# Will this change to a Trainium2 kernel pass its check?

The kernel runs 3 model parts in a row (whispd, granmoe, helium) on the 8 cores of one Trainium2 chip. It is written with Tile and Bass and kept as a source tree under src/, which a build step joins into one file. The check builds it, runs it in the instruction-level simulator with the race detector on, and compares the outputs with a reference. The source before the change passes.

## The change

~~~diff
--- a/src/schedule.py
+++ b/src/schedule.py
@@ -56,7 +56,9 @@
     cross_kv.values_copied(k, 0)
     qkv.queries(k, index)
     qkv.keys(k, index)
+    biases.values(k)
     qkv.values(k, index)
+    warm.spin(k, 4, bank=0)
     self_attn.scores(k)
     self_attn.maxima(k)
     cross_kv.turned(k, 1, index)
@@ -64,7 +66,7 @@
     consts.below_keys(k, 0, 4)
     warm.spin(k, 6, bank=0)
     self_attn.rows(k)
-    biases.values(k)
+    biases.values_kept(k)
     self_attn.shift(k)
     warm.spin(k, 5, bank=0)
     self_attn.mix(k)
--- a/src/whispd/biases.py
+++ b/src/whispd/biases.py
@@ -20,8 +20,9 @@
     for n, first in enumerate((B_CV, B_V)):
         last = row(k.pe, bank[:, 192 * n : 192 * n + 192], t.ones[0:1, 0:128], t.rows[0:1, first : first + 192], opens=n == 0)
     last.then_inc(k.sem("bias.pe"), 1)
+def values_kept(k):
     wait(k, k.dve, ("bias.pe", 2))
-    k.dve.tensor_copy(out=t.v_bias[:].rearrange("p n v -> p (n v)"), in_=bank[:, 0:384]).then_inc(k.sem("bias.dve"), 1)
+    k.dve.tensor_copy(out=k.t.v_bias[:].rearrange("p n v -> p (n v)"), in_=k.ps[1][:, 0:384]).then_inc(k.sem("bias.dve"), 1)
 def keys_out(k, out, bank, n, width, sem):
     t, dve = k.t, k.dve
     both = bank[0:E, 0 : 2 * width].rearrange("e (h r) -> e h r", h=2)
~~~

## Review

The diff splits biases.values in two and moves its PE half ahead of qkv.values in src/schedule.py, with a new warm.spin(k, 4, bank=0). What order of calls surrounds the two hunks, and which stages run between the moved matmuls and the copy values_kept?

~~~text
$ cat -n src/schedule.py | sed -n '25,100p'
25	    stream.issue(k, every)
26	    tables.logs(k)
27	    k.locate()
28	    wait(k, k.pe, ("consts.warm", 1))
29	    warm.spin(k, 32, bank=3, on=k.t.turn_all)
30	    vectors.fetch(k, k.pool, "values", loads.group(k, "values"))
31	    consts.emit(k)
32	    vectors.fetch(k, k.pool, "out", loads.below_x(k))
33	    exchange.meet(k)
34	    for name in ("cross", "mlp"):
35	        vectors.fetch(k, k.pool, name, loads.group(k, name))
36	def whispd(k, index):
37	    self_attention(k, index)
38	    cross_attention(k, index)
39	    feed_forward(k, index)
40	def self_attention(k, index):
41	    t = k.t
42	    wait(k, k.pe, ("consts.pool", 1), ("consts.dve", 2))
43	    norms.statistics(k, index)
44	    norms.normalize(k)
45	    cross_kv.turned(k, 0, index)
46	    cross_kv.lifted(k, 0)
47	    norms.first_gains(k)
48	    norms.turn_in(k)
49	    cross_kv.product_keys(k, 0, index)
50	    qkv.seed(k)
51	    biases.keys(k)
52	    consts.around_values(k)
53	    biases.keys_kept(k)
54	    cross_kv.keys_copied(k, 0)
55	    cross_kv.product_values(k, 0, index)
56	    cross_kv.values_copied(k, 0)
57	    qkv.queries(k, index)
58	    qkv.keys(k, index)
59	    qkv.values(k, index)
60	    self_attn.scores(k)
61	    self_attn.maxima(k)
62	    cross_kv.turned(k, 1, index)
63	    cross_kv.lifted(k, 1)
64	    consts.below_keys(k, 0, 4)
65	    warm.spin(k, 6, bank=0)
66	    self_attn.rows(k)
67	    biases.values(k)
68	    self_attn.shift(k)
69	    warm.spin(k, 5, bank=0)
70	    self_attn.mix(k)
71	    cross_kv.product_keys(k, 1, index)
72	    warm.spin(k, 8, bank=3)
73	    self_attn.turned(k)
74	    cross_kv.keys_copied(k, 1)
75	    out_proj.gather(k, "heads", t.mix_t, t.mix_all, ("self.dve", 7))
76	    source_tiles(k, index)
77	    out_proj.project(k, "heads", index, "wo", t.mix_all)
78	def source_tiles(k, index):
79	    for i in range(1, 6):
80	        if i < 5:
81	            cross_kv.turned(k, i + 1, index)
82	            cross_kv.lifted(k, i + 1)
83	        if i > 1:
84	            cross_kv.product_keys(k, i, index)
85	            cross_kv.keys_copied(k, i)
86	        cross_kv.product_values(k, i, index)
87	        cross_kv.values_copied(k, i)
88	        if i < 5:
89	            consts.below_keys(k, 2 * i + 2, 2 * i + 4)
90	        if i == 2:
91	            out_proj.seed_x(k, index)
92	        if i != 2:
93	            cross_kv.piece(k, max(i - 2, 0))
94	        if i == 4:
95	            cross_q.seed(k)
96	    norms.other_gains(k)
97	def cross_attention(k, index):
98	    t = k.t
99	    wait(k, k.pe, ("kv.keys", 12))
100	    warm.spin(k, 38, bank=6)
~~~

Between the moved matmuls and values_kept now run qkv.values, a spin on bank 0, scores, maxima, turned(k, 1), lifted(k, 1), below_keys, another spin on bank 0 and rows. Which bank, waits and row sources does biases.values use?

~~~text
$ cat -n src/whispd/biases.py | sed -n '1,50p'
1	from src.common.kinds import ADD
2	from src.common.matmul import row
3	from src.common.order import wait
4	from src.whispd.config import B_CK, B_CV, B_K, B_V, E
5	def keys(k):
6	    t, bank = k.t, k.ps[5]
7	    for n, first in enumerate((B_CK, B_K)):
8	        for h in range(3):
9	            at, column = E if h == 1 else 0, 3 * n + h
10	            last = row(k.pe, bank[at : at + E, column : column + 1], t.rows[0:1, first + h * E : first + h * E + E], t.ones[0:1, 0:1], opens=column < 2)
11	    last.then_inc(k.sem("bias.pe"), 1)
12	def keys_kept(k):
13	    wait(k, k.dve, ("bias.pe", 1))
14	    by_head = k.ps[5][:, 0:6].rearrange("e (n h) -> e n h", n=2)
15	    for some, heads in ((slice(0, E), slice(0, 3, 2)), (slice(E, 2 * E), slice(1, 2))):
16	        k.dve.tensor_copy(out=k.t.k_bias[some, :, heads], in_=by_head[some, :, heads]).then_inc(k.sem("bias.dve"), 1)
17	def values(k):
18	    t, bank = k.t, k.ps[1]
19	    wait(k, k.pe, ("vec.values", 32))
20	    for n, first in enumerate((B_CV, B_V)):
21	        last = row(k.pe, bank[:, 192 * n : 192 * n + 192], t.ones[0:1, 0:128], t.rows[0:1, first : first + 192], opens=n == 0)
22	    last.then_inc(k.sem("bias.pe"), 1)
23	    wait(k, k.dve, ("bias.pe", 2))
24	    k.dve.tensor_copy(out=t.v_bias[:].rearrange("p n v -> p (n v)"), in_=bank[:, 0:384]).then_inc(k.sem("bias.dve"), 1)
25	def keys_out(k, out, bank, n, width, sem):
26	    t, dve = k.t, k.dve
27	    both = bank[0:E, 0 : 2 * width].rearrange("e (h r) -> e h r", h=2)
28	    wide = t.k_bias[0:E, n, 0:3:2].rearrange("e (h o) -> e h o", o=1).broadcast_to([E, 2, width])
29	    dve.tensor_tensor(out=out[:, 0:3:2, :], in0=both, in1=wide, op=ADD).then_inc(sem, 1)
30	    dve.tensor_scalar(out=out[:, 1, :], in0=bank[E : 2 * E, 0:width], scalar1=t.k_bias[E : 2 * E, n, 1:2], scalar2=None, op0=ADD).then_inc(sem, 1)
~~~

biases.values writes k.ps[1], columns 0 to 384, from the PE after vec.values 32, and the DVE copy waits for bias.pe 2. Which lines of src/ index k.ps, so that the other users of bank 1 and of bank 0 can be listed?

~~~text
$ grep -rnE '\bps\[|k\.ps\b' src
src/common/warm.py:4:        k.pe.matmul(k.ps[bank][:, 0:128], lhsT=on[:], rhs=on[:], start=True, stop=True, skip_group_check=True)
src/whispd/cross_attn.py:15:    bank = k.ps[2 + n % RING]
src/whispd/cross_attn.py:32:    src = k.ps[4][E : E + 1, h * 96 : h * 96 + 96]
src/whispd/cross_attn.py:40:    copy(out=k.t.queries_c[E : E + 1, h, :], in_=k.ps[4][E : E + 1, h * 96 : h * 96 + 96]).then_inc(k.sem("cross.row"), 1)
src/whispd/cross_attn.py:43:    bank = k.ps[SHIFTED[u % 2]]
src/whispd/cross_attn.py:53:    return k.ps[3 if h == HEADS - 1 else 6][0:ROWS, h * WIDE : h * WIDE + WIDE]
src/whispd/cross_attn.py:101:        mixed = by_head(k.ps[bank][0:ROWS, 0 : HEADS * WIDE])[:, some, :]
src/whispd/cross_q.py:10:    for i, (out, cols) in enumerate(pair_and_third(k.ps[4], 96)):
src/whispd/cross_q.py:13:    t, ps = k.t, k.ps[4]
src/whispd/cross_q.py:23:    k.act.copy(out=t.queries_c[0:E, 0:3:2, :], in_=ps[0:E, 0:192].rearrange("e (h q) -> e h q", h=2)).then_inc(k.sem("cq.act"), 1)
src/whispd/cross_q.py:24:    k.act.copy(out=t.queries_c[0:E, 1, :], in_=ps[E : 2 * E, 0:96]).then_inc(k.sem("cq.act"), 1)
src/whispd/cross_kv.py:26:    t, ps, mem_t = k.t, k.ps[KEYS[i]], k.t.mem_t[:, i % 2]
src/whispd/cross_kv.py:38:    chain(k.pe, k.ps[VALUES[i]][:, 0:192], [(mem_t[:, c, :], t.wcv[:, c, :]) for c in range(6)], opens=True).then_inc(k.sem("kv.pv"), 1)
src/whispd/cross_kv.py:41:    biases.keys_out(k, k.t.keys_c[0:E, i], k.ps[KEYS[i]], 0, 128, k.sem("kv.keys"))
src/whispd/cross_kv.py:44:    by_head = k.ps[VALUES[i]][:, 0:192].rearrange("r (h e) -> r h e", h=HEADS)
src/whispd/handover.py:29:            last = chain(k.pe, k.ps[bank][:, OWN * s : OWN * s + OWN], [(t.slices[:, first : first + 127 * step + 1 : step], t.fold24[:])], opens=s == 0)
src/whispd/handover.py:32:        k.dve.tensor_copy(out=t.own_t[:, lo:hi, :].rearrange("p s j -> p (s j)"), in_=k.ps[bank][:, 0 : OWN * (hi - lo)]).then_inc(k.sem("hand.t"), 1)
src/whispd/handover.py:37:        chain(k.pe, k.ps[bank][0:OWN, 0 : hi - lo], [(t.fold24[:], t.slices[:, lo:hi])], opens=True).then_inc(k.sem("hand.pe"), 1)
src/whispd/handover.py:40:    k.act.copy(out=t.own[:, 0:512], in_=k.ps[3][0:OWN, :]).then_inc(k.sem("hand.act"), 1)
src/whispd/handover.py:42:    k.dve.tensor_copy(out=t.own[:, 512:768], in_=k.ps[1][0:OWN, 0:256]).then_inc(k.sem("hand.dve"), 1)
src/whispd/mlp.py:15:    return k.ps[4 + m // 3][:, m % 3 * 96 : m % 3 * 96 + 96]
src/whispd/mlp.py:30:        k.act.activation(out=t.hid_t[:, 3 * i : 3 * i + 3, :], in_=k.ps[4 + i][:, 0:288].rearrange("f (m q) -> f m q", m=3), func=FN.Gelu_apprx_tanh).then_inc(k.sem("mlp.act"), 1)
src/whispd/mlp.py:34:        k.act.mul(k.t.quarter_x[:, lo:hi], k.ps[bank][0:ROWS, 0 : hi - lo], 0.25).then_inc(k.sem("mlp.quarter"), 1)
src/whispd/mlp.py:38:        row(k.pe, k.ps[6 + bank][0:ROWS, 0 : hi - lo], t.quarter[0:1, 0:96], t.rows[0:1, B_DOWN + lo : B_DOWN + hi], opens=True)
src/whispd/mlp.py:44:            last = chain(k.pe, k.ps[6 + bank][0:ROWS, 0 : hi - lo], [(t.hid_t[:, m, :], t.wdown[:, m, lo:hi])])
src/whispd/mlp.py:48:        k.dve.tensor_tensor(out=t.part[:, lo:hi], in0=k.ps[6 + bank][0:ROWS, 0 : hi - lo], in1=t.quarter_x[:, lo:hi], op=ADD).then_inc(k.sem("mlp.part"), 1)
src/whispd/biases.py:6:    t, bank = k.t, k.ps[5]
src/whispd/biases.py:14:    by_head = k.ps[5][:, 0:6].rearrange("e (n h) -> e n h", n=2)
src/whispd/biases.py:18:    t, bank = k.t, k.ps[1]
src/whispd/self_attn.py:9:    t, ps, pe = k.t, k.ps, k.pe
src/whispd/self_attn.py:15:        chain(pe, ps[bank][0:ROWS, 0 : n * 192].rearrange("q (h r) -> q h r", h=n), [(ident, wide)], opens=True)
src/whispd/self_attn.py:17:            last = chain(pe, ps[bank][0:ROWS, i * 192 : i * 192 + 192], [(t.queries[:, h, :], t.keys[:, h, :])])
src/whispd/self_attn.py:20:    t, ps = k.t, k.ps
src/whispd/self_attn.py:23:    softmax.negated_max(k.dve, t.neg[:, 0:2], ps[4][0:ROWS, 0:384].rearrange("q (h r) -> q h r", h=2)).then_inc(dve, 1)
src/whispd/self_attn.py:25:    softmax.negated_max(k.dve, t.neg[:, 2:3], ps[2][0:ROWS, 0:192]).then_inc(dve, 1)
src/whispd/self_attn.py:27:    t, ps, pe = k.t, k.ps, k.pe
src/whispd/self_attn.py:31:        last = softmax.max_row(pe, ps[5][E : E + 1, h * 96 : h * 96 + 96], t.neg[:, h : h + 1], t.ident)
src/whispd/self_attn.py:34:    k.act.copy(out=t.queries[E : E + 1], in_=ps[5][E : E + 1, 0:288].rearrange("e (h q) -> e h q", h=3)).then_inc(k.sem("self.act"), 1)
src/whispd/self_attn.py:36:    t, ps, pe = k.t, k.ps, k.pe
src/whispd/self_attn.py:41:        chain(pe, ps[bank][0:ROWS, 0:288].rearrange("r (h q) -> r h q", h=3), [(t.ident[0:ROWS, 0:ROWS], hidden)], opens=True)
(96 lines in all)
~~~

The grep printed 40 of 96 lines, so its list is partial; it shows scores on banks given by a loop, rows on bank 5, cross_kv by tables KEYS and VALUES. Which banks do those tables and turned take, and what do values_copied and product_values read and wait for?

~~~text
$ cat -n src/whispd/cross_kv.py | sed -n '1,60p'
1	from src.common import exchange
2	from src.common.matmul import chain
3	from src.common.order import wait
4	from src.common.stream import need
5	from src.common.transpose import turn
6	from src.whispd import biases
7	from src.whispd.config import E, HEADS, WIDE
8	from src.whispd.qkv import pair_and_third
9	OWN = 6
10	PIECES = ((0, 2, 0), (2, 4, 1), (4, 5, 1), (5, 6, 1))
11	ARRIVED = [2 * exchange.ACROSS * sum(n == m for _, _, m in PIECES) for n in (0, 1)]
12	KEYS = (6, 0, 6, 5, 6, 5)
13	VALUES = (0, 2, 3, 2, 3, 2)
14	def values(t, i):
15	    return t.values_c[:, i, 0 : HEADS * WIDE].rearrange("p (h e) -> p h e", h=HEADS)
16	def turned(k, i, index):
17	    t = k.t
18	    need(k, k.pe, index, f"mem.{(0, 1, 1, 3, 3, 3)[i]}")
19	    wait(k, k.pe, ("kv.mem_t", i))
20	    turn(k.pe, [(k.pb[7][:, c * 128 : c * 128 + 128], t.mem[:, i, c:768:6]) for c in range(6)], t.ident).then_inc(k.sem("kv.turned"), 1)
21	def lifted(k, i):
22	    t = k.t
23	    wait(k, k.act, ("kv.turned", i + 1), ("kv.pv", max(i - 1, 0)))
24	    k.act.copy(out=t.mem_t[:, i % 2], in_=k.pb[7][:, 0:768].rearrange("p (c r) -> p c r", c=6)).then_inc(k.sem("kv.mem_t"), 1)
25	def product_keys(k, i, index):
26	    t, ps, mem_t = k.t, k.ps[KEYS[i]], k.t.mem_t[:, i % 2]
27	    if i == 0:
28	        need(k, k.pe, index, "wck.0")
29	    wait(k, k.pe, ("kv.keys", max(2 * i - 2, 0)), ("kv.mem_t", i + 1))
30	    for n, (out, cols) in enumerate(pair_and_third(ps, 128)):
31	        last = chain(k.pe, out, [(t.wck[:, c, cols], mem_t[:, c, :]) for c in range(6)], opens=n == 0)
32	    last.then_inc(k.sem("kv.pk"), 1)
33	def product_values(k, i, index):
34	    t, mem_t = k.t, k.t.mem_t[:, i % 2]
35	    if i == 0:
36	        need(k, k.pe, index, "wcv.0")
37	    wait(k, k.pe, ("kv.vals", max(i - 1, 0)), ("kv.mem_t", i + 1))
38	    chain(k.pe, k.ps[VALUES[i]][:, 0:192], [(mem_t[:, c, :], t.wcv[:, c, :]) for c in range(6)], opens=True).then_inc(k.sem("kv.pv"), 1)
39	def keys_copied(k, i):
40	    wait(k, k.dve, ("kv.pk", i + 1), ("bias.dve", 2))
41	    biases.keys_out(k, k.t.keys_c[0:E, i], k.ps[KEYS[i]], 0, 128, k.sem("kv.keys"))
42	def values_copied(k, i):
43	    wait(k, k.act, ("kv.pv", i + 1), *((("consts.dve", 3),) if i == 0 else ()))
44	    by_head = k.ps[VALUES[i]][:, 0:192].rearrange("r (h e) -> r h e", h=HEADS)
45	    k.act.copy(out=values(k.t, i)[:, :, 0:E], in_=by_head).then_inc(k.sem("kv.vals"), 1)
46	def piece(k, n):
47	    t, (lo, hi, count) = k.t, PIECES[n]
48	    wait(k, k.pool, ("kv.keys", 2 * hi), ("kv.vals", hi))
49	    flat = lambda ap: ap.rearrange("p i h e -> p (i h e)")
50	    exchange.across_halves(k, f"kv.in{count}", [
51	        (flat(t.keys_c[0:E, OWN + lo : OWN + hi]), flat(t.keys_c[0:E, lo:hi])),
52	        tuple(t.values_c[:, a + lo : a + hi].rearrange("p i w -> p (i w)") for a in (OWN, 0)),
53	    ])
~~~

The same partial grep points to src/whispd/self_attn.py for scores, maxima, rows and shift, which run around the moved work. Which banks does each write, and for which semaphores does the PE or DVE wait there?

~~~text
$ cat -n src/whispd/self_attn.py | sed -n '1,75p'
1	from src.common import softmax
2	from src.common.kinds import ds
3	from src.common.matmul import chain
4	from src.common.order import wait
5	from src.common.transpose import turn
6	from src.whispd.config import E, HEADS, ROWS, SCALE, WIDE
7	SHIFTED = (4, 2)
8	def scores(k):
9	    t, ps, pe = k.t, k.ps, k.pe
10	    ident = t.ident[0:ROWS, 0:ROWS]
11	    wait(k, pe, ("consts.pool", 3), ("consts.dve", 3), ("qkv.act", 2), ("qkv.dve", 2))
12	    for bank, heads in ((4, (0, 1)), (2, (2,))):
13	        n = len(heads)
14	        wide = t.mask[:, ds(k.at.pe_mask, 192)].rearrange("q (o r) -> q o r", o=1).broadcast_to([ROWS, n, 192])
15	        chain(pe, ps[bank][0:ROWS, 0 : n * 192].rearrange("q (h r) -> q h r", h=n), [(ident, wide)], opens=True)
16	        for i, h in enumerate(heads):
17	            last = chain(pe, ps[bank][0:ROWS, i * 192 : i * 192 + 192], [(t.queries[:, h, :], t.keys[:, h, :])])
18	        last.then_inc(k.sem("self.pe"), 1)
19	def maxima(k):
20	    t, ps = k.t, k.ps
21	    done, dve = k.sem("self.pe"), k.sem("self.dve")
22	    k.dve.wait_ge(done, 1)
23	    softmax.negated_max(k.dve, t.neg[:, 0:2], ps[4][0:ROWS, 0:384].rearrange("q (h r) -> q h r", h=2)).then_inc(dve, 1)
24	    k.dve.wait_ge(done, 2)
25	    softmax.negated_max(k.dve, t.neg[:, 2:3], ps[2][0:ROWS, 0:192]).then_inc(dve, 1)
26	def rows(k):
27	    t, ps, pe = k.t, k.ps, k.pe
28	    done = k.sem("self.pe")
29	    wait(k, pe, ("self.dve", 2))
30	    for h in range(HEADS):
31	        last = softmax.max_row(pe, ps[5][E : E + 1, h * 96 : h * 96 + 96], t.neg[:, h : h + 1], t.ident)
32	    last.then_inc(done, 1)
33	    k.act.wait_ge(done, 3)
34	    k.act.copy(out=t.queries[E : E + 1], in_=ps[5][E : E + 1, 0:288].rearrange("e (h q) -> e h q", h=3)).then_inc(k.sem("self.act"), 1)
35	def shift(k):
36	    t, ps, pe = k.t, k.ps, k.pe
37	    done = k.sem("self.pe")
38	    strip = t.mask_t[:].rearrange("r j q -> r (j q)")
39	    for j, bank in enumerate(SHIFTED):
40	        hidden = strip[:, ds(k.at.pe_mask + 96 * j, 96)].rearrange("r (o q) -> r o q", o=1).broadcast_to([ROWS, HEADS, 96])
41	        chain(pe, ps[bank][0:ROWS, 0:288].rearrange("r (h q) -> r h q", h=3), [(t.ident[0:ROWS, 0:ROWS], hidden)], opens=True)
42	    wait(k, pe, ("self.act", 1))
43	    for j, bank in enumerate(SHIFTED):
44	        for h in range(HEADS):
45	            last = chain(pe, ps[bank][0:ROWS, h * 96 : h * 96 + 96], [(t.keys[:, h, j * 96 : j * 96 + 96], t.queries[:, h, :])])
46	        last.then_inc(done, 1)
47	        k.act.wait_ge(done, 4 + j)
48	        softmax.weights(k.act, t.probs[:, j, :], ps[bank][0:ROWS, 0:288], SCALE).then_inc(k.sem("self.act"), 1)
49	def mix(k):
50	    t, ps, pe = k.t, k.ps, k.pe
51	    done = k.sem("self.pe")
52	    wait(k, pe, ("qkv.act", 3))
53	    for j in range(2):
54	        wait(k, pe, ("self.act", 2 + j))
55	        for h in range(HEADS):
56	            last = chain(pe, ps[5][0:ROWS, h * WIDE : h * WIDE + WIDE], [(t.probs[:, j, h * 96 : h * 96 + 96], t.values[:, j, h, :])], opens=j == 0 and h == 0)
57	    last.then_inc(done, 1)
58	    wait(k, k.dve, ("self.pe", 6), ("bias.dve", 3))
59	    mixed = ps[5][0:ROWS, 0 : HEADS * WIDE].rearrange("q (h e) -> q h e", h=HEADS)
60	    softmax.divide(k.dve, t.mixed[:].rearrange("q (h e) -> q h e", h=HEADS), mixed, t.inverse[:], k.sem("self.dve"), 2, t.v_bias[0:ROWS, 1, :])
61	def turned(k):
62	    t, done = k.t, k.sem("self.pe")
63	    wait(k, k.pe, ("self.dve", 6))
64	    turn(k.pe, [(k.pb[4][0:32, j * 96 : j * 96 + 96], t.mixed[:, j:192:6]) for j in range(6)], t.ident).then_inc(done, 1)
65	    k.dve.wait_ge(done, 7)
66	    k.dve.tensor_copy(out=t.mix_t[:], in_=k.pb[4][0:32, 0:576]).then_inc(k.sem("self.dve"), 1)
~~~

Bank 0: product_values(0) fills it (VALUES[0] = 0, cross_kv.py:38), ACT reads it at lines 42-45; scores waits for qkv.act 2 and uses banks 4 and 2. The diff puts biases.values ahead of qkv.values and a bank 0 spin between qkv.values and scores. What do the functions of src/whispd/qkv.py wait for and which banks do they use?

~~~text
$ grep -rnE . src/whispd/qkv.py
1:from src.common.kinds import ds
2:from src.common.matmul import chain, row
3:from src.common.order import wait
4:from src.common.prenorm import ORDER, ready
5:from src.common.stream import need
6:from src.whispd import biases
7:from src.whispd.config import B_Q, E, ROWS
8:def pair_and_third(bank, n):
9:    return ((bank[:, 0:n], slice(0, 2 * E)), (bank[0:E, n : 2 * n], slice(2 * E, 3 * E)))
10:def seed(k):
11:    wait(k, k.pe, ("vec.keys", 48))
12:    for i, (out, cols) in enumerate(pair_and_third(k.ps[4], ROWS)):
13:        row(k.pe, out, k.t.rows[0:1, B_Q + cols.start : B_Q + cols.stop], k.t.ones[0:1, 0:ROWS], opens=i == 0)
14:def queries(k, index):
15:    t, act, bank = k.t, k.sem("qkv.act"), k.ps[4]
16:    need(k, k.pe, index, "wq.0")
17:    mine = ds(k.at.pe_rows, ROWS)
18:    for out, cols in pair_and_third(bank, ROWS):
19:        for c in ORDER:
20:            if cols.start == 0:
21:                ready(k, k.pe, "ln_a", c)
22:            last = chain(k.pe, out, [(t.wq[:, c, cols], t.h_t[:, c, mine])])
23:    last.then_inc(k.sem("qkv.pe"), 1)
24:    k.act.wait_ge(k.sem("qkv.pe"), 1)
25:    k.act.copy(out=t.queries[0:E, 0:3:2, :], in_=bank[0:E, 0 : 2 * ROWS].rearrange("e (h q) -> e h q", h=2)).then_inc(act, 1)
26:    k.act.copy(out=t.queries[0:E, 1, :], in_=bank[E : 2 * E, 0:ROWS]).then_inc(act, 1)
27:def keys(k, index):
28:    t, pe = k.t, k.pe
29:    need(k, pe, index, "wk.0")
30:    for i, (out, cols) in enumerate(pair_and_third(k.ps[2], 2 * ROWS)):
31:        last = chain(pe, out, [(t.wk[:, c, cols], t.h_t[:, c, :]) for c in range(6)], opens=i == 0)
32:    last.then_inc(k.sem("qkv.pe"), 1)
33:    wait(k, k.dve, ("qkv.pe", 2), ("bias.dve", 2))
34:    biases.keys_out(k, t.keys[0:E], k.ps[2], 1, 2 * ROWS, k.sem("qkv.dve"))
35:def values(k, index):
36:    t, pe, bank = k.t, k.pe, k.ps[3]
37:    need(k, pe, index, "wv.0")
38:    for j in range(2):
39:        last = chain(pe, bank[0:ROWS, j * 192 : j * 192 + 192], [(t.h_t[:, c, j * 96 : j * 96 + 96], t.wv[:, c, :]) for c in range(6)], opens=j == 0)
40:    last.then_inc(k.sem("qkv.pe"), 1)
(42 lines in all)
~~~

What warm.spin, called by the diff with 4 and bank=0, waits for is still open; src/common/warm.py:4 writes columns 0 to 128 of its bank. Does any wait on the PE stand in warm.py before that matmul?

~~~text
$ grep -rnE . src/common/warm.py
1:def spin(k, count, bank=7, on=None):
2:    on = k.t.ident if on is None else on
3:    for _ in range(count):
4:        k.pe.matmul(k.ps[bank][:, 0:128], lhsT=on[:], rhs=on[:], start=True, stop=True, skip_group_check=True)
~~~

warm.py has no wait, so the new spin relies on earlier PE waits: need, ready and vec.values. No wait on kv.vals stands in the printed qkv lines. What do wait in order.py, need in stream.py and ready in prenorm.py lower to, and can one of them reach values_copied(0)?

~~~text
$ grep -rnE 'def (wait|need|ready|issue|normalize)\b|wait_ge|kv\.vals|vec\.values|bias\.(pe|dve)|"ln_a|ln_a' src
src/pace.py:4:    ("wup.5", 8, (("kv.vals", 6),)),
src/common/stream.py:8:    engine.wait_ge(slot(k, i), 16 * (i // RING + 1))
src/common/stream.py:9:def issue(k, loads, first=0, end=None):
src/common/stream.py:15:            k.sp.wait_ge(k.sem(name), count)
src/common/stream.py:26:def need(k, engine, index, name):
src/common/order.py:1:def wait(k, engine, *conditions):
src/common/order.py:3:        engine.wait_ge(k.sem(name), count)
src/common/exchange.py:22:    k.pool.wait_ge(k.sem("own"), n - 1)
src/common/exchange.py:34:            k.pool.wait_ge(k.sem("own"), own)
src/common/exchange.py:43:    engine.wait_ge(k.sem(name), count)
src/common/exchange.py:46:        engine.wait_ge(k.sem(name + ".left"), count)
src/common/exchange.py:63:            k.pool.wait_ge(k.sem("blank"), i)
src/common/exchange.py:65:            k.pool.wait_ge(k.sem("blank"), i + 1)
src/common/softmax.py:13:    dve.wait_ge(sem, at + 1)
src/common/prenorm.py:12:        k.dve.wait_ge(d, 3 * i + 2)
src/common/prenorm.py:19:    k.act.wait_ge(a, 2 * i + 1)
src/common/prenorm.py:21:def normalize(k, name, tiles):
src/common/prenorm.py:24:        k.dve.wait_ge(k.sem(name + ".act"), 2 * i + 2)
src/common/prenorm.py:31:    k.dve.wait_ge(k.sem(name + ".act"), 2)
src/common/prenorm.py:47:    k.dve.wait_ge(k.sem(name + ".pe"), 1)
src/common/prenorm.py:51:    k.act.wait_ge(k.sem(name + ".pe"), 2)
src/common/prenorm.py:60:def ready(k, engine, name, c):
src/common/prenorm.py:61:    engine.wait_ge(k.sem(name + (".lo" if c < 3 else ".hi")), c % 3 + 1)
src/whispd/cross_attn.py:23:    k.dve.wait_ge(k.sem("cross.s"), n + 1)
src/whispd/cross_attn.py:27:        k.dve.wait_ge(k.sem("cross.max"), n + 1)
src/whispd/cross_attn.py:37:    engine.wait_ge(k.sem("cross.r"), h + 1)
src/whispd/cross_attn.py:39:        engine.wait_ge(k.sem("cross.row"), h)
src/whispd/cross_attn.py:44:    wait(k, k.pe, ("cross.exp", u - 1) if u >= 2 else ("kv.vals", 6))
src/whispd/cross_attn.py:49:    k.act.wait_ge(k.sem("cross.st"), u + 1)
src/whispd/cross_q.py:22:    k.act.wait_ge(k.sem("cq.pe"), 1)
src/whispd/cross_kv.py:37:    wait(k, k.pe, ("kv.vals", max(i - 1, 0)), ("kv.mem_t", i + 1))
src/whispd/cross_kv.py:40:    wait(k, k.dve, ("kv.pk", i + 1), ("bias.dve", 2))
src/whispd/cross_kv.py:45:    k.act.copy(out=values(k.t, i)[:, :, 0:E], in_=by_head).then_inc(k.sem("kv.vals"), 1)
src/whispd/cross_kv.py:48:    wait(k, k.pool, ("kv.keys", 2 * hi), ("kv.vals", hi))
src/whispd/biases.py:11:    last.then_inc(k.sem("bias.pe"), 1)
src/whispd/biases.py:13:    wait(k, k.dve, ("bias.pe", 1))
src/whispd/biases.py:16:        k.dve.tensor_copy(out=k.t.k_bias[some, :, heads], in_=by_head[some, :, heads]).then_inc(k.sem("bias.dve"), 1)
src/whispd/biases.py:19:    wait(k, k.pe, ("vec.values", 32))
src/whispd/biases.py:22:    last.then_inc(k.sem("bias.pe"), 1)
src/whispd/biases.py:23:    wait(k, k.dve, ("bias.pe", 2))
(67 lines in all)
~~~

Wait lowers to wait_ge; ready (prenorm.py:61) waits on ln_a.lo and ln_a.hi, which the grep does not tie to an engine. Who increments them, and at which place of the ACT order?

~~~text
$ cat -n src/common/prenorm.py | sed -n '1,61p'
1	from src.common import warm
2	from src.common.kinds import ADD, FN, MUL, SUB
3	from src.common.order import wait
4	from src.common.transpose import turn
5	EPS = 1e-5
6	def statistics(k, name, tiles):
7	    t, d = k.t, k.sem(name + ".dve")
8	    for i, tile in enumerate(tiles):
9	        for j, (src, _, waits) in enumerate(tile):
10	            wait(k, k.dve, *waits)
11	            k.dve.bn_stats(out=t.ln_stats[:, i, j, :], in_=src).then_inc(d, 1)
12	        k.dve.wait_ge(d, 3 * i + 2)
13	        k.dve.bn_aggr(out=t.ln_mean[:, i, :], in_=t.ln_stats[:, i].rearrange("p a b -> p (a b)")).then_inc(d, 1)
14	        rstd(k, name, i)
15	def rstd(k, name, i):
16	    t, a = k.t, k.sem(name + ".act")
17	    wait(k, k.act, (name + ".dve", 3 * i + 3))
18	    k.act.activation(out=t.ln_rstd[:, i : i + 1], in_=t.ln_mean[:, i, 1:2], func=FN.Ln, bias=EPS).then_inc(a, 1)
19	    k.act.wait_ge(a, 2 * i + 1)
20	    k.act.activation(out=t.ln_rstd[:, i : i + 1], in_=t.ln_rstd[:, i : i + 1], func=FN.Exp, scale=-0.5).then_inc(a, 1)
21	def normalize(k, name, tiles):
22	    t, d = k.t, k.sem(name + ".dve")
23	    for i, tile in enumerate(tiles):
24	        k.dve.wait_ge(k.sem(name + ".act"), 2 * i + 2)
25	        for src, first, _ in tile:
26	            xn = t.xn[:, i, first : first + src.shape[-1]]
27	            k.dve.tensor_scalar(out=xn, in0=src, scalar1=t.ln_mean[:, i, 0:1], scalar2=t.ln_rstd[:, i : i + 1], op0=SUB, op1=MUL).then_inc(d, 1)
28	def normalize_banks(k, name, tile):
29	    t, d = k.t, k.sem(name + ".dve")
30	    (one, _, _), (two, first, _) = tile
31	    k.dve.wait_ge(k.sem(name + ".act"), 2)
32	    k.dve.scalar_tensor_tensor(out=t.ln_shift[:], in0=t.ln_mean[:, 0, 0:1], scalar=-1.0, in1=t.ln_rstd[:, 0:1], op0=MUL, op1=MUL).then_inc(d, 1)
33	    k.dve.tensor_scalar(out=t.xn[:, 0, 0:first], in0=one, scalar1=t.ln_mean[:, 0, 0:1], scalar2=t.ln_rstd[:, 0:1], op0=SUB, op1=MUL).then_inc(d, 1)
34	    wait(k, k.act, (name + ".dve", 4))
35	    k.act.activation(out=t.xn[:, 0, first:768], in_=two, func=FN.Identity, scale=t.ln_rstd[:, 0:1], bias=t.ln_shift[:, 0:1]).then_inc(k.sem(name + ".act"), 1)
36	def transposed(k, name, m, gain, bias, bank, out, ready_at):
37	    t, rows = k.t, 96 * m
38	    for i in range(m):
39	        if i:
40	            warm.spin(k, 3, bank=1)
41	        wait(k, k.pe, *ready_at[i])
42	        for part in (0, 1):
43	            dst = k.pb[bank + part]
44	            last = turn(k.pe, [(dst[:, c * rows + i * 96 : c * rows + i * 96 + 96], t.xn[:, i, 3 * part + c : 768 : 6]) for c in range(3)], t.ident)
45	            if i == m - 1:
46	                last.then_inc(k.sem(name + ".pe"), 1)
47	    k.dve.wait_ge(k.sem(name + ".pe"), 1)
48	    for c in range(3):
49	        src = k.pb[bank][:, c * rows : (c + 1) * rows]
50	        k.dve.tensor_scalar(out=out[:, c, :], in0=src, scalar1=gain[:, c : c + 1], scalar2=bias[:, c : c + 1], op0=MUL, op1=ADD).then_inc(k.sem(name + ".lo"), 1)
51	    k.act.wait_ge(k.sem(name + ".pe"), 2)
52	    for c in range(3, 6):
53	        src = k.pb[bank + 1][:, (c - 3) * rows : (c - 2) * rows]
54	        k.act.activation(out=out[:, c, :], in_=src, func=FN.Identity, scale=gain[:, c : c + 1], bias=bias[:, c : c + 1]).then_inc(k.sem(name + ".hi"), 1)
55	def residual(k, name, tile, gain, bias, bank, out):
56	    statistics(k, name, [tile])
57	    normalize_banks(k, name, tile)
58	    transposed(k, name, 1, gain, bias, bank, out, [[(name + ".dve", 5), (name + ".act", 3)]])
59	ORDER = (0, 3, 1, 4, 2, 5)
60	def ready(k, engine, name, c):
61	    engine.wait_ge(k.sem(name + (".lo" if c < 3 else ".hi")), c % 3 + 1)
~~~

Besides ready and vec.values, the PE waits between product_values(0) and the spin are need for wq.0, wk.0 and wv.0 through stream.py. Does the pacing in pace.py make one of those loads wait for ACT progress past values_copied(0)?

~~~text
$ grep -rnE . src/pace.py
1:from src.common.stream import RING
2:STEPS = (
3:    ("wco.0", 6, ()),
4:    ("wup.5", 8, (("kv.vals", 6),)),
5:    ("wd0.2", 8, (("cross.mix_t", 2),)),
6:    ("wd1.1", 8, (("mlp.part", 2),)),
7:    ("wd1.3", 8, (("hand.t", 2),)),
8:)
9:EVEN = ("wd0.1", 7)
10:def set(loads):
11:    steps, ahead, even = {name: (n, after) for name, n, after in STEPS}, loads[0].ahead, RING
12:    for load in loads:
13:        ahead, after = steps.pop(load.name, (ahead, ()))
14:        even = EVEN[1] if load.name == EVEN[0] else even
15:        load.ahead, load.even, load.after = ahead, min(ahead, even), (*after, *load.after)
16:    assert not steps, steps
~~~

The grep shows need at stream.py:26 and the slot wait at line 8, without the slot order. On which engine are the loads issued, and in which slot order?

~~~text
$ cat -n src/common/stream.py | sed -n '1,34p'
1	RING = 8
2	class Load:
3	    def __init__(self, name, dst, src, after=(), ahead=RING):
4	        self.name, self.dst, self.src, self.after, self.ahead, self.even = name, dst, src, after, ahead, ahead
5	def slot(k, i):
6	    return k.sem(f"stream.{i % RING}")
7	def complete(k, engine, i):
8	    engine.wait_ge(slot(k, i), 16 * (i // RING + 1))
9	def issue(k, loads, first=0, end=None):
10	    for i, load in list(enumerate(loads))[first:end]:
11	        if load.even < load.ahead:
12	            before = i - load.even
13	            k.sp.wait_op(slot(k, before), _even_only(k, 16 * (before // RING + 1)), "sem-ge")
14	        for name, count in load.after:
15	            k.sp.wait_ge(k.sem(name), count)
16	        for before in sorted({i - load.ahead, i - RING}):
17	            if before >= 0:
18	                complete(k, k.sp, before)
19	        k.sp.dma_start(out=load.dst, in_=load.src).then_inc(slot(k, i), 16)
20	def _even_only(k, count):
21	    if not hasattr(k, "sp_counts"):
22	        k.sp_counts, k.sp_rank = {}, k.sp.partition_id()
23	    if count not in k.sp_counts:
24	        k.sp_counts[count] = k.sp.snap(count - k.sp_rank % 2 * count)
25	    return k.sp_counts[count]
26	def need(k, engine, index, name):
27	    complete(k, engine, index[name])
~~~

ACT increments ln_a.hi in transposed before it reaches values_copied(0); pace.py delays wup.5 on kv.vals, and issue runs on SP with per-load after lists. Which after lists do wq, wk and wv carry, what feeds consts.dve 3, and which bank does turn_in pass to transposed?

~~~text
$ grep -rnE 'Load\(|after=|transposed\(|"consts\.dve"|"w[qkv]\b|"w[qkv]\.|mem\.[0-9{]|"vec\.values|\bdef (around_values|turn_in)\b' src
src/schedule.py:42:    wait(k, k.pe, ("consts.pool", 1), ("consts.dve", 2))
src/common/stream.py:3:    def __init__(self, name, dst, src, after=(), ahead=RING):
src/common/consts.py:5:    t, dve, pool, d = k.t, k.dve, k.pool, k.sem("consts.dve")
src/common/consts.py:19:    wait(k, pool, ("consts.dve", 1))
src/common/consts.py:25:def around_values(k):
src/common/consts.py:27:    k.dve.memset(k.t.values_c[:, 0:6, 64:208], 1.0).then_inc(k.sem("consts.dve"), 1)
src/common/consts.py:31:    t, dve, d = k.t, k.dve, k.sem("consts.dve")
src/common/consts.py:37:    wait(k, dve, ("consts.dve", 7))
src/common/consts.py:39:    wait(k, dve, ("consts.dve", 8))
src/common/prenorm.py:36:def transposed(k, name, m, gain, bias, bank, out, ready_at):
src/common/prenorm.py:58:    transposed(k, name, 1, gain, bias, bank, out, [[(name + ".dve", 5), (name + ".act", 3)]])
src/whispd/cross_kv.py:18:    need(k, k.pe, index, f"mem.{(0, 1, 1, 3, 3, 3)[i]}")
src/whispd/cross_kv.py:43:    wait(k, k.act, ("kv.pv", i + 1), *((("consts.dve", 3),) if i == 0 else ()))
src/whispd/handover.py:26:    wait(k, k.pe, ("consts.dve", 7))
src/whispd/biases.py:19:    wait(k, k.pe, ("vec.values", 32))
src/whispd/plan.py:5:    ("wq", [128, 6, 192], BF16),
src/whispd/plan.py:6:    ("wk", [128, 6, 192], BF16),
src/whispd/plan.py:7:    ("wv", [128, 6, 192], BF16),
src/whispd/self_attn.py:11:    wait(k, pe, ("consts.pool", 3), ("consts.dve", 3), ("qkv.act", 2), ("qkv.dve", 2))
src/whispd/loads.py:24:    return [Load(f"{dst}.{i}", w[:, n * i : n * i + n, :], src[:, n * i : n * i + n, :]) for i in range(pieces)]
src/whispd/loads.py:27:    mem = [Load(f"mem.{a}", k.t.mem[:, a:b, :], mem[:, a:b, :]) for a, b in ((0, 1), (1, 3), (3, 6))]
src/whispd/loads.py:29:    down = [Load(f"wdown.{m}", k.t.wdown[:, m, :], down[:, m, :]) for m in range(6)]
src/whispd/loads.py:31:        Load("x", k.t.x[0:96], k.ins["whispd_x"].rearrange("(p r) d -> r p d", p=2)),
src/whispd/loads.py:35:        *_rows(k, "wq", "w_q"),
src/whispd/loads.py:36:        *_rows(k, "wk", "w_k"),
src/whispd/loads.py:37:        *_rows(k, "wv", "w_v"),
src/whispd/qkv.py:16:    need(k, k.pe, index, "wq.0")
src/whispd/qkv.py:29:    need(k, pe, index, "wk.0")
src/whispd/qkv.py:37:    need(k, pe, index, "wv.0")
src/whispd/norms.py:19:def turn_in(k):
src/whispd/norms.py:24:    prenorm.transposed(k, "ln_a", 2, _of(k, c.GAIN_A), _of(k, c.BIAS_A), 2, t.h_t, ready)
src/granmoe/experts.py:45:    wait(k, k.pe, ("consts.dve", 9), ("hand.act", 1), ("hand.dve", 1))
src/granmoe/loads.py:16:                out += [Load(f"{short}{e}.{s + c}", dst[:, s + c : s + c + 2, :], rows[:, c : c + 2, :]) for c in range(0, n, 2)]
src/granmoe/loads.py:18:        out += [Load(f"wd{e}.{c}", dst[:, c, :], rows[:, c, :]) for c in range(4)]
src/helium/loads.py:17:        out += [Load(f"{name}_cache.{n}", dst[:, 8 * n : 8 * n + 8, :], src[:, n], READ_OUT if name == "k" else READ_OUT2) for n in range(3)]
src/helium/loads.py:28:            out.append(Load(f"w{name}_h.{i}", dst[:, h, c : c + n, :], src[:, h, c : c + n, :], READ_OUT))
src/helium/loads.py:31:    out += [Load(f"woh.{i}", t.woh[:, 4 * i : 4 * i + 4, :], src[:, 4 * i : 4 * i + 4, :], LATE) for i in range(4)]
~~~

The loads of wq, wk and wv at src/whispd/loads.py:24 and 35-37 show no after list in the printed lines, consts.dve 3 matches the DVE memset of consts.py:27, and turn_in passes bank 2. The order of the loads in the stream and all users of bank 1 were not shown. Does the bank 0 overwrite by the new spin make the run fail?

## Verdict

1. The change moves the PE half of biases.values ahead of qkv.values, adds warm.spin(k, 4, bank=0) before scores, and leaves the DVE copy at the old place as values_kept.
2. Bank 0: product_values(0) writes columns 0 to 192 (cross_kv.py:13, 38). ACT reads them in values_copied(0), lines 42-45, after kv.pv 1 and consts.dve 3. The spin writes columns 0 to 128 of bank 0 without a wait (warm.py:1-4).
3. Before, the first later spin on bank 0 (schedule.py:65) followed scores, where PE waits for qkv.act 2 (self_attn.py:11). ACT gives these increments in queries (qkv.py:25-26), behind values_copied(0) in its order, so the read was over.
4. Now PE reaches the spin with waits on loads, ln_a.lo, ln_a.hi and vec.values. ACT increments ln_a.hi in transposed (prenorm.py:52-54), before values_copied(0). The printed pace entry with kv.vals concerns wup.5. No printed wait reaches kv.vals 1, so read and overwrite are unordered. This weighs most.
5. Bank 1: the matmuls of biases.values and the copy keep bias.pe 2 between them (biases.py:22-23), and mix still waits for bias.dve 3 (self_attn.py:58). qkv.values, scores, cross_kv.turned(1) and rows in between use other banks; users outside the printed lines remain open, a small risk.
6. vec.values 32 now stands earlier on PE; its fetch precedes the layer (schedule.py:30), so a block is unlikely, though the fetch code was not read.

Forecast: data race.

## The check

~~~text
tile_stack_whispd_granmoe_helium.py: 47 modules, 1776 lines
E   concourse.bass_interp.WorkerRaceCondition: Worker process crashed during simulation: 1 (exit code 1), 2 (exit code 1), 3 (exit code 1), 4 (exit code 1), 5 (exit code 1), 6 (exit code 1), 7 (exit code 1), 8 (exit code 1)
E   Worker 1 raised bass_rust.PsumBankConflict: PSUM bank conflict (core 0): PE WRITE(banks) and the earlier Activation READ(banks) both use PSUM bank 0, partitions 0-31, and nothing orders them: the earlier instruction is Activation instruction #14 and engine PE is only synchronized with Activation instructions through #13. Two engines may not access one 2048-byte PSUM bank within the same 32-partition quadrant at the same time, reads included and whether or not their bytes overlap (here partitions 0-127 on Activation and 0-127 on PE): the bank is one single-ported RAM per partition and the hardware does not arbitrate. On trn2 the NEFF runs to completion and NRT reports TRAINIUM_NC_ERROR_TYPE_PSUM_COLLISION (NRT_EXEC_COMPLETED_WITH_ERR, code 1004), a colliding read can return corrupted data and a colliding Activation or DVE write is mostly dropped; measured for every pairing of a PE write, an Activation read or write and a DVE read or write in one block, clean across quadrants and across banks. Order the two with a semaphore wait, or put them on different banks. (neuron-cc's schedul
E   Prior Instruction I-758 : ACT TensorCopy wait:S[consts.dve]>=3 out=[dt.bfloat16@timed_kernel/values_c_141_set:[[2496, 128], [65, 3], [1, 64]]] in=[dt.float32@banks_set:[[4096, 128], [1, 192]]]  update:S[kv.vals]++1 layer=timed_kernel
E   Current Instruction I-816 :  PE Matmult out=[dt.float32@banks_set:[[4096, 128], [1, 128]]] in=[dt.bfloat16@timed_kernel/ident_94_set:[[128, 128], [1, 128]], dt.bfloat16@timed_kernel/ident_94_set:[[128, 128], [1, 128]]] start_tensor_calc=True stop_tensor_calc=True tile_size=(128, 128) tile_position=(0, 0)  layer=timed_kernel
E   Prior READ AP: PhysicalAccessPattern(ap=[[4096, 128], [1, 192]], offset=0, dtype=dt.float32, dynamic_ap_info=None, memref='banks', memsetref='banks_set', shape_register=None, bass_ap=None)
E   Current WRITE AP: PhysicalAccessPattern(ap=[[4096, 128], [1, 128]], offset=0, dtype=dt.float32, dynamic_ap_info=None, memref='banks', memsetref='banks_set', shape_register=None, bass_ap=None)
E   Prior Instruction Traceback:
E     File "test_sim_stack_whispd_granmoe_helium.py", line 1161, in test_tile_stack_whispd_granmoe_helium
E       _rtest()
E     File "test_sim_stack_whispd_granmoe_helium.py", line 867, in test_tile_stack_whispd_granmoe_helium
E       _ret = tile_stack_whispd_granmoe_helium_kernel(tc, ins, outs)
E     File "src/main.py:24, in tile_stack_whispd_granmoe_helium_kernel
E       schedule__emit(k)
E     File "src/schedule.py:18, in schedule__emit
E       schedule__whispd(k, index)
E     File "src/schedule.py:37, in schedule__whispd
E       schedule__self_attention(k, index)
E     File "src/schedule.py:56, in schedule__self_attention
E       whispd_cross_kv__values_copied(k, 0)
E     File "src/whispd/cross_kv.py:45, in whispd_cross_kv__values_copied
E       k.act.copy(out=whispd_cross_kv__values(k.t, i)[:, :, 0:whispd_config__E], in_=by_head).then_inc(k.sem("kv.vals"), 1)
E   Current Instruction Traceback:
E     File "test_sim_stack_whispd_granmoe_helium.py", line 1161, in test_tile_stack_whispd_granmoe_helium
E       _rtest()
E     File "test_sim_stack_whispd_granmoe_helium.py", line 867, in test_tile_stack_whispd_granmoe_helium
E       _ret = tile_stack_whispd_granmoe_helium_kernel(tc, ins, outs)
E     File "src/main.py:24, in tile_stack_whispd_granmoe_helium_kernel
E       schedule__emit(k)
E     File "src/schedule.py:18, in schedule__emit
E       schedule__whispd(k, index)
E     File "src/schedule.py:37, in schedule__whispd
E       schedule__self_attention(k, index)
E     File "src/schedule.py:61, in schedule__self_attention
E       common_warm__spin(k, 4, bank=0)
E     File "src/common/warm.py:4, in common_warm__spin
E       k.pe.matmul(k.ps[bank][:, 0:128], lhsT=on[:], rhs=on[:], start=True, stop=True, skip_group_check=True)
E   (The other workers' errors are in this exception's `raised`, and on stderr.)
1 failed
~~~

## Finding the cause

The check confirms the forecast race: the PE matmul of the new spin against the ACT copy of values_copied(0) on bank 0. product_keys(0) waits for kv.mem_t 1, given by the ACT read of pb[7], so bank 7 is a candidate. Which lines of src/ index k.pb or call spin, with which banks?

~~~text
$ grep -rnE 'pb\[|pb\b.*=|\.spin\(|def spin|banks' src
src/main.py:15:    slab, banks = arena.slab(nc)
src/main.py:16:    with slab, banks as psum:
src/schedule.py:29:    warm.spin(k, 32, bank=3, on=k.t.turn_all)
src/schedule.py:61:    warm.spin(k, 4, bank=0)
src/schedule.py:67:    warm.spin(k, 6, bank=0)
src/schedule.py:71:    warm.spin(k, 5, bank=0)
src/schedule.py:74:    warm.spin(k, 8, bank=3)
src/schedule.py:102:    warm.spin(k, 38, bank=6)
src/schedule.py:105:    warm.spin(k, 8, bank=6)
src/schedule.py:112:    warm.spin(k, 44, bank=3)
src/schedule.py:118:    warm.spin(k, NORM, bank=3)
src/schedule.py:146:    warm.spin(k, 8, bank=4)
src/schedule.py:158:    warm.spin(k, 12, bank=7)
src/common/warm.py:1:def spin(k, count, bank=7, on=None):
src/common/arena.py:26:def banks(psum):
src/common/arena.py:34:        nc.psum_tensor("banks", [128, 8 * 512], F32),
src/common/context.py:9:        self.ps, self.pb = arena.banks(psum)
src/common/prenorm.py:28:def normalize_banks(k, name, tile):
src/common/prenorm.py:40:            warm.spin(k, 3, bank=1)
src/common/prenorm.py:43:            dst = k.pb[bank + part]
src/common/prenorm.py:49:        src = k.pb[bank][:, c * rows : (c + 1) * rows]
src/common/prenorm.py:53:        src = k.pb[bank + 1][:, (c - 3) * rows : (c - 2) * rows]
src/common/prenorm.py:57:    normalize_banks(k, name, tile)
src/whispd/cross_attn.py:68:            warm.spin(k, 4, bank=6)
src/whispd/cross_attn.py:91:    warm.spin(k, 3, bank=4)
src/whispd/cross_attn.py:93:    warm.spin(k, 6, bank=4)
src/whispd/cross_attn.py:106:        turn(k.pe, [(k.pb[bank][0:32, j * 96 : j * 96 + 96], t.mixed[:, 3 * n + j : 192 : 6]) for j in range(3)], t.ident).then_inc(k.sem("cross.turned"), 1)
src/whispd/cross_attn.py:108:        k.dve.tensor_copy(out=t.mix_t2[:, 288 * n : 288 * n + 288], in_=k.pb[bank][0:32, 0:288]).then_inc(k.sem("cross.mix_t"), 1)
src/whispd/cross_q.py:18:                warm.spin(k, 2, bank=6)
src/whispd/cross_kv.py:20:    turn(k.pe, [(k.pb[7][:, c * 128 : c * 128 + 128], t.mem[:, i, c:768:6]) for c in range(6)], t.ident).then_inc(k.sem("kv.turned"), 1)
src/whispd/cross_kv.py:24:    k.act.copy(out=t.mem_t[:, i % 2], in_=k.pb[7][:, 0:768].rearrange("p (c r) -> p c r", c=6)).then_inc(k.sem("kv.mem_t"), 1)
src/whispd/handover.py:24:    warm.spin(k, 28, bank=4)
src/whispd/handover.py:38:    warm.spin(k, 50, bank=4)
src/whispd/self_attn.py:64:    turn(k.pe, [(k.pb[4][0:32, j * 96 : j * 96 + 96], t.mixed[:, j:192:6]) for j in range(6)], t.ident).then_inc(done, 1)
src/whispd/self_attn.py:66:    k.dve.tensor_copy(out=t.mix_t[:], in_=k.pb[4][0:32, 0:576]).then_inc(k.sem("self.dve"), 1)
src/granmoe/experts.py:38:    turn(k.pe, [(k.pb[2 + ring][:, 128 * c : 128 * c + 128], t.hidden[:, ring, 128 * c : 128 * c + 128]) for c in range(4)], t.ident).then_inc(k.sem("moe.t"), 1)
src/granmoe/experts.py:42:    k.dve.tensor_copy(out=t.hidden_t[:, ring], in_=k.pb[2 + ring][:, 0:512].rearrange("f (c t) -> f c t", c=4)).then_inc(k.sem("moe.hid_t"), 1)
src/helium/output.py:27:        turn(k.pe, [(k.pb[bank][0:B, 0:128], t.y_t[:, m, :])], t.ident).then_inc(k.sem("hel.pe"), 1)
src/helium/output.py:29:    k.act.copy(out=t.y_own[:, 0:128], in_=k.pb[TURNED[0]][0:B, 0:128]).then_inc(k.sem("hel.act"), 1)
src/helium/output.py:31:    k.dve.tensor_copy(out=t.y_own[:, 128:256], in_=k.pb[TURNED[1]][0:B, 0:128]).then_inc(k.sem("hel.dve"), 1)
(47 lines in all)
~~~

Bank 7 appears in the printed lines as the default of spin, at schedule.py:158 and through pb[7] in cross_kv.py:20 and 24; those two lines stand between waits on kv.mem_t. Does the kernel pass once the new spin at schedule.py:61 writes bank 7 in place of bank 0?

The message names PSUM bank 0: a PE matmul (schedule.py:61, warm.py:4) writes columns 0 to 128 while the ACT copy of values_copied(0) (cross_kv.py:45) reads columns 0 to 192, and PE is synchronized with ACT only through #13, one short of #14. product_values(0) filled that bank; the PE waits printed on the way to the new spin do not include kv.vals 1. Before the change the first spin on bank 0 after it followed scores, whose wait for qkv.act 2 (self_attn.py:11) comes behind the copy in ACT order. The added line warm.spin(k, 4, bank=0) set it off. On bank 7 the last ACT read is lifted(0), and product_keys(0) already waited for its kv.mem_t 1 (cross_kv.py:29).

~~~diff
--- a/src/schedule.py
+++ b/src/schedule.py
@@ -58,7 +58,7 @@
     qkv.keys(k, index)
     biases.values(k)
     qkv.values(k, index)
-    warm.spin(k, 4, bank=0)
+    warm.spin(k, 4, bank=7)
     self_attn.scores(k)
     self_attn.maxima(k)
     cross_kv.turned(k, 1, index)
~~~

The kernel likely passes: PE has seen kv.mem_t 1 before it spins on bank 7, and turned(1) later rewrites that bank from the same PE before lifted(1) reads it. The early bias matmuls and values_kept stay as the change placed them; a conflict on bank 1 is the residual risk.

~~~text
tile_stack_whispd_granmoe_helium.py: 47 modules, 1776 lines
Relative error of output 0 in the simulator: 4.685e-03
Relative error of output 1 in the simulator: 5.387e-03
Relative error of output 2 in the simulator: 6.358e-03
1 passed
~~~

## Why

The added warm.spin(k, 4, bank=0) in src/schedule.py lets PE write columns 0 to 128 of PSUM bank 0 with nothing ordering it behind the ACT copy of values_copied(0) (src/whispd/cross_kv.py:45), which reads columns 0 to 192 there. The check raised PsumBankConflict: PE was synchronized with ACT through #13, and the copy is #14. With only the bank of that spin changed to 7, the run passed, the split of biases.values still in place. In these runs, the bank 0 spins after scores held behind the wait for qkv.act 2 (src/whispd/self_attn.py:11), which ACT gives after that copy, and the added spin held on bank 7, behind the wait for kv.mem_t 1, given by lifted(0) as it reads that bank, while the same spin on bank 0, ahead of the qkv.act 2 wait, failed.

Read before the verdict: src/schedule.py:25-100, src/whispd/biases.py:1-50, src/whispd/cross_kv.py:1-60, src/whispd/self_attn.py:1-75, src/common/prenorm.py:1-61, src/common/stream.py:1-34.
